# Will this change to a Trainium2 kernel pass its check?

The kernel runs 3 model parts in a row (swinl, vae, smol135) on the 8 cores of one Trainium2 chip. It is written with Tile and Bass and kept as a source tree under src/, which a build step joins into one file. The check builds it, runs it in the instruction-level simulator with the race detector on, and compares the outputs with a reference. The source before the change passes.

## The change

~~~diff
--- a/src/schedule.py
+++ b/src/schedule.py
@@ -140,19 +140,20 @@
     total = {r: sum(s.get(r, 0) for s in sent) for r in range(v_config.IN)}
     return lambda: settle(k, cc, gone, total, [key_board.whole(), value_board.whole()])
 GAPS = dict(
-    projected=(2, 0),
+    projected=(0, 1),
     selected=(0, 0),
-    turned=(2, 0),
-    queued=(2, 0),
-    scored=(1, 0),
+    turned=(0, 2),
+    queued=(0, 0),
+    scored=(3, 0),
     raised=(1, 0),
     weighted=(0, 0),
-    valued=(0, 4),
-    sent=(4, 3),
-    summed=(4, 0),
-    added=(3, 0),
-    hidden=(1, 2),
-    parted=(6, 0),
+    valued=(2, 0),
+    mixed=(0, 4),
+    sent=(5, 0),
+    summed=(0, 0),
+    added=(1, 0),
+    hidden=(3, 0),
+    parted=(11, 0),
 )
 def smol(k, settle_positions):
     work = Filler({name: pieces for name, (pieces, _) in GAPS.items()})
@@ -160,7 +161,7 @@
     def gap(name):
         work.gap(name)
         if count := GAPS[name][1]:
-            consts.warm(k, k.ps("v_pTp").bitcast(F32), count)
+            consts.warm(k, k.ps("m_mid2" if k.arena.now == len(STEPS) - 1 else "v_s1")[:], count)
     every = own.tray(k).whole()
     with block(k, [k.sb("m_mixes")[:], k.sb("m_parts")[:], every], 2 + len(own.SENDERS)) as cc:
         mixes_landed, parts_landed, *rows_landed = cc.sems
@@ -178,6 +179,7 @@
         m_attend.mix(k, cc, mixes_landed)
         k.step("m_mlp")
         m_qkv.tokens(k)
+        gap("mixed")
         gap("sent")
         k.nc.scalar.preload_act_table_set("silu_and_others")
         m_mlp.project(k, gap)
--- a/src/vae/own.py
+++ b/src/vae/own.py
@@ -31,7 +31,7 @@
     score = [each(lambda k, j, i=i: _products(k, i, j), range(2)) for i in range(2)]
     low, soft = each(_maximum, range(2)), each(_weights, range(2))
     scale, turned = each(_scale, range(2)), each(_turn, range(2))
-    out = [*score[0], *score[1], low[0], soft[0], low[1], soft[1], scale[0], turned[0], scale[1], turned[1]]
+    out = [*score[0], low[0], soft[0], *score[1], low[1], soft[1], scale[0], turned[0], scale[1], turned[1]]
     out += each(_sums, range(KT)) + each(_mix, range(KT))
     return out + each(_project, range(KT)) + each(_rows, range(2))
 def _halves(k, i):
~~~

## Review

The change re-spaces filler pieces and warm matmuls in src/schedule.py, changes the PSUM tile the warm matmuls write, and reorders score pieces in src/vae/own.py. How does the second half of src/schedule.py use GAPS, STEPS and the warm target?

~~~text
$ cat -n src/schedule.py | sed -n '125,202p'
125	        tail.part(k, cc, parts_landed)
126	        own.fetch_keys(k, key_board)
127	        stream.behind(k.sb("v_part"))
128	        own.stage_values(k, value_board)
129	        keys.drain()
130	        own.queries(k)
131	        tail.base(k)
132	        busy(1)
133	        tail.combine(k, lambda: k.nc.vector.memset(gate, 0.0), busy)
134	        k.nc.gpsimd.memset(gate, 0.0)
135	        k.step("m_pre")
136	        sent.append(share(k, cc, value_board, values_landed, gone))
137	    own.fetch_values(k, value_board)
138	    s_store.store(k, rows)
139	    settle_rows()
140	    total = {r: sum(s.get(r, 0) for s in sent) for r in range(v_config.IN)}
141	    return lambda: settle(k, cc, gone, total, [key_board.whole(), value_board.whole()])
142	GAPS = dict(
143	    projected=(2, 0),
144	    selected=(0, 0),
145	    turned=(2, 0),
146	    queued=(2, 0),
147	    scored=(1, 0),
148	    raised=(1, 0),
149	    weighted=(0, 0),
150	    valued=(0, 4),
151	    sent=(4, 3),
152	    summed=(4, 0),
153	    added=(3, 0),
154	    hidden=(1, 2),
155	    parted=(6, 0),
156	)
157	def smol(k, settle_positions):
158	    work = Filler({name: pieces for name, (pieces, _) in GAPS.items()})
159	    work.add(*own.pieces(k))
160	    def gap(name):
161	        work.gap(name)
162	        if count := GAPS[name][1]:
163	            consts.warm(k, k.ps("v_pTp").bitcast(F32), count)
164	    every = own.tray(k).whole()
165	    with block(k, [k.sb("m_mixes")[:], k.sb("m_parts")[:], every], 2 + len(own.SENDERS)) as cc:
166	        mixes_landed, parts_landed, *rows_landed = cc.sems
167	        k.step("m_in")
168	        cache.pad_scores(k)
169	        m_qkv.run(k, gap)
170	        k.step("m_attn")
171	        m_attend.scores(k, gap)
172	        m_attend.turn_weights(k)
173	        m_attend.shares(k)
174	        gap("weighted")
175	        m_attend.values(k)
176	        gap("valued")
177	        m_attend.spread_shares(k)
178	        m_attend.mix(k, cc, mixes_landed)
179	        k.step("m_mlp")
180	        m_qkv.tokens(k)
181	        gap("sent")
182	        k.nc.scalar.preload_act_table_set("silu_and_others")
183	        m_mlp.project(k, gap)
184	        m_mlp.hidden(k, gap)
185	        m_mlp.down(k, cc, parts_landed)
186	        settle_positions()
187	        gap("parted")
188	        assert not work.pieces
189	        own.send(k, cc, rows_landed)
190	    own.store(k)
191	    m_mlp.finish(k)
192	def run(tc, ins, outs):
193	    arena = Arena(STEPS, all_buffers())
194	    with ExitStack() as stack:
195	        arena.open(tc, stack)
196	        s_qkv.blank_keys(tc.nc, arena.sbuf("s_k"))
197	        k = Kit(tc, ins, outs, arena)
198	        stream = Stream(k, ins["swinl_b_o"].rearrange("(a c) -> a c", a=1)[:, 0:32])
199	        with tc.manual_schedule():
200	            prepare(k, stream)
201	            swinl(k, stream)
202	            smol(k, vae(k, stream))
~~~

What are STEPS and the order of phases in the first part of src/schedule.py?

~~~text
$ cat -n src/schedule.py | sed -n '1,70p'
1	from contextlib import ExitStack
2	import numpy as np
3	from src.common import consts
4	from src.common.arena import Arena
5	from src.common.base import F32, Kit
6	from src.common.exchange import block, settle, share
7	from src.common.filler import Filler
8	from src.common.stream import Stream
9	from src.common.stream import plan as stream_plan
10	from src.smol import attend as m_attend
11	from src.smol import cache
12	from src.smol import config as m_config
13	from src.smol import mlp as m_mlp
14	from src.smol import plan as m_plan
15	from src.smol import qkv as m_qkv
16	from src.swinl import attention, mix, proj
17	from src.swinl import mlp as s_mlp
18	from src.swinl import norm as s_norm
19	from src.swinl import plan as s_plan
20	from src.swinl import qkv as s_qkv
21	from src.swinl import store as s_store
22	from src.swinl.config import GROUPS
23	from src.vae import config as v_config
24	from src.vae import conv, own, tail
25	from src.vae import norm as v_norm
26	from src.vae import plan as v_plan
27	from src.vae import qkv as v_qkv
28	STEPS = (
29	    *("s_begin", "s_norm", "s_qkv", "s_attn", "s_last", "s_end", "s_swap", "s_mlp"),
30	    *("v_gn1", "v_conv1", "v_conv2", "v_gn3", "v_tail"),
31	    *("m_pre", "m_in", "m_attn", "m_mlp"),
32	)
33	EDGES = np.array(v_config.EDGES, np.float32)
34	PAIRS = m_config.SEQ * m_config.KV
35	def all_buffers():
36	    return consts.plan("s_begin", "m_mlp") + stream_plan("s_begin", "m_mlp") + s_plan.plan() + v_plan.plan() + m_plan.plan()
37	def prepare(k, stream):
38	    k.nc.scalar.preload_act_table_set("natural_log_exp_and_others")
39	    s_plan.COLS.blank(k, k.nc.gpsimd)
40	    m_plan.COLS.blank(k, k.nc.gpsimd)
41	    stream.run(s_plan.first_loads(k))
42	    consts.build(k)
43	    consts.warm(k, k.ps("s_warm")[:], 10)
44	    s_qkv.prepare(k)
45	    proj.seed(k)
46	    stream.run(s_plan.attention_loads(k))
47	    consts.build_edge(k, k.nc.inline_tensor(EDGES, name="edges"))
48	    s_plan.own_rows(k)
49	    stream.run(s_plan.mlp_loads(k))
50	    stream.run(v_plan.small_loads(k) + m_plan.COLS.loads(k))
51	def swinl(k, stream):
52	    k.step("s_norm")
53	    s_norm.run(k)
54	    with ExitStack() as stack:
55	        pairs = []
56	        attention.run(k, lambda: pairs.append(stack.enter_context(mix.exchange(k))))
57	        mix.swap(k, *pairs)
58	    k.step("s_swap")
59	    for i in range(2):
60	        proj.mine(k, i, [GROUPS - 1])
61	    s_plan.LATE.turn(k)
62	    s_plan.last_bias(k)
63	    proj.theirs(k)
64	    stream.behind(k.sb("s_send")[:, GROUPS - 1])
65	    proj.norm(k)
66	    k.nc.scalar.preload_act_table_set("gelu_apprx_tanh_and_others")
67	    k.step("s_mlp")
68	    loads_ahead(k, stream)
69	    s_mlp.run(k)
70	    s_mlp.evacuate(k, 1)
~~~

STEPS ends with m_mlp, so the warm target is m_mid2 there and v_s1 before. How does the arena in src/common/arena.py place tiles, and what does arena.now mean when a tile is fetched by name?

~~~text
$ cat -n src/common/arena.py | sed -n '1,69p'
1	from math import prod
2	from src.common.base import BF, F32, size_of
3	SBUF_BYTES = 204 * 1024
4	BANK_BYTES = 2048
5	BANKS = 8
6	class Buf:
7	    space, unit = "sbuf", 64
8	    def __init__(self, name, shape, dtype, first, last):
9	        self.name, self.shape, self.dtype, self.first, self.last = name, list(shape), dtype, first, last
10	        self.units = -(-prod(self.shape[1:]) * size_of(dtype) // self.unit)
11	class Bank(Buf):
12	    space, unit = "psum", BANK_BYTES
13	    def __init__(self, name, shape, dtype, first, last, at=None):
14	        super().__init__(name, shape, dtype, first, last)
15	        self.at = at
16	def first_fit(bufs, span, limit):
17	    placed = []
18	    hand = [b for b in bufs if getattr(b, "at", None) is not None]
19	    rest = sorted((b for b in bufs if b not in hand), key=lambda b: -b.units * (1 + span(b)[1] - span(b)[0]))
20	    start = {}
21	    for b in hand + rest:
22	        lo, hi = span(b)
23	        busy = sorted((s, s + n) for s, n, l, h in placed if l <= hi and lo <= h)
24	        at = getattr(b, "at", None)
25	        if at is None:
26	            at = 0
27	            for s, e in busy:
28	                if s - at >= b.units:
29	                    break
30	                at = max(at, e)
31	        assert at + b.units <= limit, f"{b.name}: no room ({at + b.units} of {limit} units)"
32	        placed.append((at, b.units, lo, hi))
33	        start[b.name] = at
34	    return start
35	class Arena:
36	    def __init__(self, steps, bufs):
37	        self.order, self.now = {s: i for i, s in enumerate(steps)}, 0
38	        span = self.span
39	        self.bufs = {b.name: b for b in bufs}
40	        assert len(self.bufs) == len(bufs), [b.name for b in bufs if self.bufs[b.name] is not b]
41	        sb = [b for b in bufs if b.space == "sbuf"]
42	        self.start = first_fit(sb, span, SBUF_BYTES // Buf.unit)
43	        self.start |= first_fit([b for b in bufs if b.space == "psum"], span, BANKS)
44	        self.high = max(self.start[b.name] + b.units for b in sb) * Buf.unit
45	        self.tiles, self.pools = {}, {}
46	    def span(self, b):
47	        return self.order[b.first], self.order[b.last]
48	    def step(self, name):
49	        assert self.order[name] >= self.now, name
50	        self.now = self.order[name]
51	    def open(self, tc, stack):
52	        self.pools["sbuf"] = stack.enter_context(tc.sbuf_pool(name="arena", bufs=1))
53	        self.pools["psum"] = stack.enter_context(tc.psum_pool(name="banks", bufs=1))
54	    def _tile(self, name, space):
55	        b = self.bufs[name]
56	        first, last = self.span(b)
57	        assert b.space == space and first <= self.now <= last, f"{name} in step {list(self.order)[self.now]}"
58	        if name not in self.tiles:
59	            at = self.start[name] * b.unit
60	            self.tiles[name] = self.pools[space].tile(b.shape, b.dtype, name=name, offset=at)
61	        return self.tiles[name]
62	    def sbuf(self, name):
63	        return self._tile(name, "sbuf")
64	    def psum(self, name):
65	        return self._tile(name, "psum")
66	def sb(name, shape, first, last, dtype=BF):
67	    return Buf(name, shape, dtype, first, last)
68	def ps(name, shape, first, last, dtype=F32, at=None):
69	    return Bank(name, shape, dtype, first, last, at)
~~~

The arena refuses a tile outside its steps. For a tile without at, first_fit picks units that are free of the tiles placed before whose steps meet its own; a tile with at goes where it is told, with no such test. What does each piece of src/vae/own.py read and write, and in which order?

~~~text
$ cat -n src/vae/own.py | sed -n '1,80p'
1	from src.common.base import ALU, BF, FN
2	from src.common.exchange import Board, Tray, copies_at, post, to_root_apart
3	from src.common.products import accumulate, channels
4	from src.common.softmax import low, weights
5	from src.common.turns import turn, turn_tiles
6	from src.vae import qkv
7	from src.vae.config import CH, IN, KT, LAST, N, ROWS, TILE, TILES
8	from src.vae.plan import COLS
9	FULL = 512
10	def _keys(row):
11	    return row.rearrange("(p f) -> p f", p=128)
12	def _values(row):
13	    return row.rearrange("(i p c) -> p i c", i=2, p=TILE)
14	def boards(k):
15	    return Board(k, "keys", 128 * KT * N, IN, BF), Board(k, "values", N * CH, IN, BF)
16	def stage_keys(k, board):
17	    post(k, board, _keys, k.sb("v_k")[:].rearrange("p t n -> p (t n)"))
18	def stage_values(k, board):
19	    post(k, board, _values, k.sb("v_v")[:])
20	def fetch_keys(k, board):
21	    copies_at(k, range(IN), [(k.sb("v_ks")[:].rearrange("p r t n -> p r (t n)"), board.whole().rearrange("r (p f) -> p r f", p=128))])
22	def fetch_values(k, board):
23	    rows = board.whole().rearrange("r (n c) -> (r n) c", c=CH)[:ROWS].rearrange("(j p) c -> p j c", p=128)
24	    half = TILES // 2
25	    copies_at(k, range(IN), [(k.sb("v_vs")[:, part], rows[:, part]) for part in (slice(0, half), slice(half, TILES))])
26	def queries(k):
27	    for o in range(KT):
28	        qkv.own_queries(k, o, k.ps(f"v_vp{o % 2}")[:, :N])
29	def pieces(k):
30	    each = lambda work, items: [lambda x=x: work(k, x) for x in items]
31	    score = [each(lambda k, j, i=i: _products(k, i, j), range(2)) for i in range(2)]
32	    low, soft = each(_maximum, range(2)), each(_weights, range(2))
33	    scale, turned = each(_scale, range(2)), each(_turn, range(2))
34	    out = [*score[0], *score[1], low[0], soft[0], low[1], soft[1], scale[0], turned[0], scale[1], turned[1]]
35	    out += each(_sums, range(KT)) + each(_mix, range(KT))
36	    return out + each(_project, range(KT)) + each(_rows, range(2))
37	def _halves(k, i):
38	    rest = ROWS - FULL
39	    return k.ps("v_s2" if i else "v_s0")[:TILE], k.ps("v_s1")[:TILE, i * rest : (i + 1) * rest]
40	def _products(k, i, j):
41	    full = FULL // N
42	    cut = FULL - full * N
43	    parts = [(slice(0, full), slice(0, N)), (slice(full, full + 1), slice(0, cut))]
44	    if j:
45	        parts = [(slice(full, full + 1), slice(cut, N)), (slice(IN - 1, IN), slice(0, LAST))]
46	    at, out = 0, _halves(k, i)[j]
47	    for cores, rows in parts:
48	        keys = lambda t: k.sb("v_ks")[:, cores, t, rows]
49	        shape = keys(0).shape
50	        acc = out[:, at : at + shape[1] * shape[2]].rearrange("p (r f) -> p r f", f=shape[2])
51	        accumulate(k, acc, [(k.sb("v_q")[:, t, i * TILE : (i + 1) * TILE], keys(t)) for t in range(KT)])
52	        at += shape[1] * shape[2]
53	def _maximum(k, i):
54	    soft = k.sb("v_soft")[:, i]
55	    for j, part in enumerate(_halves(k, i)):
56	        low(k, soft[:, j : j + 1], part)
57	    k.nc.vector.tensor_tensor(out=soft[:, 0:1], in0=soft[:, 0:1], in1=soft[:, 1:2], op=ALU.min)
58	def _weights(k, i):
59	    p, soft = k.sb("v_p")[:, i], k.sb("v_soft")[:, i]
60	    for j, part in enumerate(_halves(k, i)):
61	        out = p[:, j * FULL : j * FULL + part.shape[1]]
62	        weights(k, out, part, soft[:, 0:1], soft[:, j + 1 : j + 2])
63	def _scale(k, i):
64	    nc, p, total = k.nc, k.sb("v_p")[:, i], k.sb("v_soft")[:, i, 1:3]
65	    nc.vector.tensor_add(out=total[:, 0:1], in0=total[:, 0:1], in1=total[:, 1:2])
66	    nc.vector.reciprocal(out=total[:, 0:1], in_=total[:, 0:1])
67	    nc.vector.tensor_scalar(out=p, in0=p, scalar1=total[:, 0:1], scalar2=None, op0=ALU.mult)
68	def _turn(k, i):
69	    acc = k.ps("v_pTp")[:, : TILES * TILE].rearrange("p (j q) -> p j q", q=TILE)
70	    turn_tiles(k, lambda j: acc[:, j, :], k.sb("v_p")[:, i])
71	    k.nc.vector.tensor_copy(out=k.sb("v_pT")[:, :, i * TILE : (i + 1) * TILE], in_=acc)
72	def _place(k, bank, part):
73	    return k.ps(f"v_s{bank % 3}")[:, part * N : (part + 1) * N]
74	def _sum(k, o):
75	    return _place(k, o, o // 3)
76	def _projected(k, o):
77	    return _place(k, o + 1, 2 - o // 3)
78	def _sums(k, o):
79	    vs, pT = k.sb("v_vs"), k.sb("v_pT")
80	    accumulate(k, _sum(k, o), [(vs[:, j, o * 128 : (o + 1) * 128], pT[:, j, :]) for j in range(TILES)])
~~~

The gap function calls work.gap by name. How does src/common/filler.py take pieces, and does it require each name to be visited?

~~~text
$ cat -n src/common/filler.py | sed -n '1,12p'
1	class Filler:
2	    def __init__(self, gaps=None):
3	        self.pieces, self.gaps = [], dict(gaps or {})
4	    def add(self, *pieces):
5	        self.pieces += pieces
6	    def run(self, count):
7	        for _ in range(min(count, len(self.pieces))):
8	            self.pieces.pop(0)()
9	    def gap(self, name):
10	        self.run(self.gaps.pop(name))
11	    def drain(self):
12	        self.run(len(self.pieces))
~~~

The smol tiles are planned in src/smol/plan.py. Which steps does each of them live in?

~~~text
$ cat -n src/smol/plan.py | sed -n '1,80p'
1	from src.common.arena import ps, sb
2	from src.common.base import BF, F32, PARTS, SHARD
3	from src.common.stream import Load
4	from src.common.vectors import Columns
5	from src.smol.config import CH, COLS as WIDTH, DH, G, HC, HP, KT, KV, PAIRS, QKV, SEQ, TILES, TOK
6	from src.vae.plan import COLS as BESIDE
7	COLS = Columns(
8	    "m",
9	    [("smol135_g_a", 128), ("smol135_g_m", 128), ("smol135_cos", 32), ("smol135_sin", 32)],
10	    {"smol135_g_a": CH, "smol135_g_m": CH, "smol135_cos": 32, "smol135_sin": 32},
11	    twice=("smol135_cos", "smol135_sin"),
12	    beside=BESIDE,
13	)
14	def shards():
15	    cache = {f"smol135_{n}_past": (SHARD, None, None, None) for n in "kv"}
16	    return cache | {f"smol135_w_{n}": (None, SHARD) for n in ("gate", "up")} | {"smol135_w_down": (SHARD, None)}
17	def plan():
18	    pairs = SEQ * KV
19	    out = COLS.plan("s_begin", "v_gn1", "m_mlp")
20	    out += [
21	        sb("m_wqkv", [PARTS, KT, QKV], "s_mlp", "m_in"),
22	        sb("m_wo", [PARTS, 2, G, CH], "s_mlp", "m_mlp"),
23	        sb("m_wgu", [PARTS, KT, 2 * HC], "s_mlp", "m_mlp"),
24	        sb("m_wd", [HP, 2, CH], "s_mlp", "m_mlp"),
25	        *[sb(f"m_k{i}", [PARTS, TILES, DH], "s_mlp", "m_pre") for i in range(pairs)],
26	        sb("m_kT", [PARTS, pairs, PAIRS * 128], "v_gn1", "m_attn"),
27	        sb("m_knew", [PARTS, pairs], "v_gn1", "m_attn"),
28	        sb("m_v", [PARTS, pairs, TILES, DH], "s_mlp", "m_attn"),
29	        sb("m_rot", [DH, 2, DH], "v_gn1", "m_in"),
30	        sb("m_sel", [TOK, SEQ], "v_gn1", "m_in"),
31	        sb("m_stack", [PARTS, 32], "v_gn1", "m_attn"),
32	        sb("m_q", [PARTS, pairs, 64], "v_gn1", "m_attn"),
33	        sb("m_vnew", [PARTS, pairs * DH], "v_gn1", "m_attn"),
34	        sb("m_xg", [PARTS, KT, TOK], "m_in", "m_in"),
35	        sb("m_sq", [PARTS, 4, TOK], "m_in", "m_in"),
36	        sb("m_rms", [TOK, 4], "m_in", "m_mlp", F32),
37	        sb("m_x", [TOK, CH], "m_mlp", "m_mlp"),
38	        sb("m_qkv", [TOK, QKV], "m_in", "m_in"),
39	        sb("m_own", [DH, 12, SEQ], "m_in", "m_in"),
40	        sb("m_p", [PARTS, WIDTH], "m_attn", "m_attn"),
41	        sb("m_pT", [PARTS, 6, 128], "m_attn", "m_attn"),
42	        sb("m_max", [PARTS, 4], "m_attn", "m_attn", F32),
43	        sb("m_side", [1, 8, 128], "m_attn", "m_attn", F32),
44	        sb("m_weight", [PARTS, 32], "m_attn", "m_attn"),
45	        sb("m_pv", [PARTS, pairs * DH], "m_attn", "m_attn"),
46	        sb("m_mix", [PARTS, SEQ, 2, G], "v_gn1", "m_mlp"),
47	        sb("m_mixes", [PARTS, 8, 2 * SEQ * G], "v_gn1", "m_mlp"),
48	        sb("m_mid", [TOK, CH], "m_mlp", "m_mlp", F32),
49	        sb("m_midb", [TOK, CH], "m_mlp", "m_mlp"),
50	        sb("m_junk", [TOK, CH], "m_mlp", "m_mlp"),
51	        sb("m_midT", [PARTS, KT, TOK], "m_mlp", "m_mlp"),
52	        sb("m_gate", [TOK, HC], "m_mlp", "m_mlp", F32),
53	        sb("m_hid", [TOK, HC], "m_mlp", "m_mlp"),
54	        sb("m_hidT", [HP, 2, TOK], "m_mlp", "m_mlp"),
55	        sb("m_part", [PARTS, KT * TOK], "v_gn1", "m_mlp", F32),
56	        sb("m_parts", [PARTS, 8, KT * TOK], "v_gn1", "m_mlp", F32),
57	        sb("m_sum", [PARTS, KT, TOK], "m_mlp", "m_mlp", F32),
58	        sb("m_out", [TOK, CH], "m_mlp", "m_mlp"),
59	        *[ps(f"m_kTp{i}", [PARTS, 4, 128], "v_gn1", "m_pre", BF) for i in range(2)],
60	        *[ps(f"m_qkvp{i}", [PARTS, 512], "m_in", "m_in") for i in range(2)],
61	        ps("m_small", [PARTS, 512], "m_in", "m_in"),
62	        ps("m_s", [PARTS, 2, 512], "m_in", "m_attn", at=6),
63	        ps("m_pTp", [PARTS, 6, 128], "m_attn", "m_attn", BF),
64	        ps("m_few", [PARTS, 512], "m_attn", "m_attn"),
65	        ps("m_o", [64, 2, 512], "m_mlp", "m_mlp"),
66	        ps("m_turn2", [PARTS, 1024], "m_mlp", "m_mlp", BF),
67	        ps("m_mid2", [PARTS, 512], "m_mlp", "m_mlp"),
68	    ]
69	    return out
70	def _tall(out, src):
71	    return [(out[:, 0:4], src[0:512, :].rearrange("(t p) c -> p t c", p=PARTS)), (out[:64, 4], src[512:576, :])]
72	def projection_loads(k):
73	    ins, at, copies = k.ins, 0, []
74	    for n in "qkv":
75	        w = ins[f"smol135_w_{n}"]
76	        copies += _tall(k.sb("m_wqkv")[:, :, at : at + w.shape[1]], w)
77	        at += w.shape[1]
78	    return [Load("m_wqkv", copies)]
79	def mlp_loads(k):
80	    gu, ins = k.sb("m_wgu"), k.ins
~~~

The vae tiles are planned in src/vae/plan.py. Which steps and banks does v_s1 have, and which tiles share its bank?

~~~text
$ cat -n src/vae/plan.py | sed -n '1,80p'
1	from src.common.arena import ps, sb
2	from src.common.base import BF, F32, PARTS
3	from src.common.stream import Load
4	from src.common.vectors import Columns
5	from src.vae.config import CH, HALO, IN, KT, N, ROWS, STATS, TAIL, TILE, TILES
6	VECTORS = ("g_r1", "b_r1", "g_r2", "b_r2", "g_at", "b_at", "b_q", "b_k", "b_v", "b_o")
7	COLS = Columns("v", [(f"vae_{n}", 128) for n in VECTORS], {f"vae_{n}": CH for n in VECTORS})
8	def norm_plan():
9	    tail = KT * TAIL
10	    return [
11	        sb("v_bn", [PARTS, KT, 2, 6], "v_gn1", "v_gn3", F32),
12	        sb("v_square", [PARTS, KT * 4], "v_gn1", "v_gn3", F32),
13	        sb("v_send1", [PARTS, STATS + 8], "v_gn1", "v_conv1", F32),
14	        sb("v_recv1", [PARTS, 10, STATS + 8], "s_begin", "v_conv1", F32),
15	        sb("v_send2", [PARTS, STATS], "v_conv1", "v_conv1", F32),
16	        sb("v_recv2", [PARTS, 8, STATS], "s_begin", "v_conv1", F32),
17	        sb("v_send3", [PARTS, STATS + tail], "v_conv2", "v_gn3", F32),
18	        sb("v_recv3", [PARTS, 8, STATS + tail], "s_begin", "v_tail", F32),
19	        sb("v_sum", [PARTS, 2 * KT], "v_gn1", "v_gn3", F32),
20	        sb("v_coef", [PARTS, 5, KT], "v_gn1", "v_gn3", F32),
21	        ps("v_mean", [PARTS, 2 * KT], "v_gn1", "v_gn3"),
22	        ps("v_warm", [PARTS, 512], "v_gn1", "v_tail"),
23	    ]
24	def conv_plan():
25	    return [
26	        sb("v_x", [PARTS, KT, N + 2 * HALO], "s_mlp", "v_conv2"),
27	        *[sb(f"v_h1_{t}", [PARTS, N + 4], "v_gn1", "v_conv1") for t in range(KT)],
28	        sb("v_brows1", [2, CH], "s_begin", "v_conv1"),
29	        sb("v_brows2", [1, CH], "s_begin", "v_conv2"),
30	        sb("v_y1", [PARTS, KT, N + 2], "v_conv1", "v_conv2", F32),
31	        *[sb(f"v_h2_{t}", [PARTS, N + 2], "v_conv1", "v_conv2") for t in range(KT)],
32	        sb("v_x3", [PARTS, KT, N], "v_conv2", "m_mlp", F32),
33	    ] + [ps(f"v_c{o}", [PARTS, 256], "v_conv1", "v_conv2") for o in range(KT)]
34	def tail_plan():
35	    return [
36	        sb("v_h3t", [PARTS, KT, TAIL], "v_gn3", "v_tail"),
37	        sb("v_qt", [PARTS, KT, TAIL], "v_gn3", "v_tail"),
38	        sb("v_xbt", [PARTS, KT, TAIL], "v_tail", "v_tail", F32),
39	        sb("v_bqs", [PARTS, KT], "v_gn1", "m_mlp", F32),
40	        sb("v_keymask", [1, N], "s_begin", "v_tail"),
41	        sb("v_pt", [TAIL, N], "v_tail", "v_tail"),
42	        sb("v_ptT", [TILE, 2, TAIL], "v_tail", "v_tail"),
43	        sb("v_part", [TAIL, CH // 2 + 2], "v_tail", "v_tail", F32),
44	        sb("v_parts", [TAIL, 8, CH // 2 + 2], "s_begin", "v_tail", F32),
45	        sb("v_share", [TAIL, 4, IN], "v_tail", "v_tail", F32),
46	        sb("v_diag", [TAIL, IN, TAIL], "v_tail", "v_tail"),
47	        sb("v_mixt", [PARTS, KT, TAIL], "v_tail", "v_tail"),
48	        sb("v_yt", [PARTS, KT, TAIL], "v_tail", "m_mlp"),
49	        ps("v_qtp", [PARTS, 3, KT, TAIL], "v_gn3", "v_tail"),
50	        ps("v_st", [TILE, 512], "v_tail", "v_tail"),
51	        ps("v_ot", [TAIL, CH], "v_tail", "v_tail"),
52	    ]
53	def own_plan():
54	    return [
55	        sb("v_q", [PARTS, KT, N], "v_tail", "m_mlp"),
56	        sb("v_k", [PARTS, KT, N], "v_gn3", "m_mlp"),
57	        sb("v_v", [TILE, 2, CH], "v_gn3", "m_mlp"),
58	        sb("v_ks", [PARTS, IN, KT, N], "v_gn1", "m_mlp"),
59	        sb("v_vs", [PARTS, TILES, CH], "v_conv1", "m_mlp"),
60	        sb("v_p", [TILE, 2, ROWS], "m_in", "m_mlp"),
61	        sb("v_soft", [TILE, 2, 3], "m_in", "m_mlp", F32),
62	        sb("v_pT", [PARTS, TILES, N], "m_in", "m_mlp"),
63	        sb("v_mixT", [PARTS, KT, N], "m_in", "m_mlp"),
64	        sb("v_yT", [PARTS, KT, N], "m_in", "m_mlp"),
65	        sb("v_all", [TILE, IN, 2, CH], "m_pre", "m_mlp"),
66	        sb("v_y", [TILE, 2, CH], "m_pre", "m_mlp"),
67	        *[ps(f"v_s{i}", [PARTS, 512], "m_in", "m_mlp", at=i + i // 2) for i in range(3)],
68	        ps("v_pTp", [PARTS, 1024], "m_attn", "m_mlp", BF, at=2),
69	    ]
70	def plan():
71	    out = COLS.plan("s_begin", "v_gn1", "m_mlp")
72	    out += [sb(f"v_wc{i}", [PARTS, 3, KT, CH], "s_mlp", f"v_conv{i}") for i in (1, 2)]
73	    out += [sb(f"v_w{n}", [PARTS, KT, CH], "s_mlp", dict(k="v_gn3", v="v_tail").get(n, "m_mlp")) for n in "qkvo"]
74	    out += [sb("v_h3", [PARTS, KT, N], "v_gn3", "m_mlp"), *[ps(f"v_kp{i}", [PARTS, 512], "v_gn3", "v_gn3") for i in range(2)], *[ps(f"v_vp{i}", [PARTS, CH], "v_tail", "v_tail") for i in range(2)]]
75	    return out + norm_plan() + conv_plan() + tail_plan() + own_plan()
76	def small_loads(k):
77	    rows = [[k.ins["vae_b_c1c"].rearrange("(a c) -> a c", a=1), k.ins["vae_time"][0:1, :]], [k.ins["vae_b_c2c"].rearrange("(a c) -> a c", a=1)]]
78	    out = [Load(f"v_brows{i}", [(k.sb(f"v_brows{i}")[j : j + 1], src) for j, src in enumerate(of)]) for i, of in enumerate(rows, 1)]
79	    return COLS.loads(k) + out
80	def _tall(src):
~~~

The printed lines give v_pTp bank 2 from m_attn on, and the warm matmuls no longer write it. Hazards: (a) _turn may read v_pTp bytes unwritten, (b) products of half 1 now follow readers of half 0 in the bank of v_s1, (c) activation table, (d) piece count. How large are ROWS, TILE and TILES?

~~~text
$ cat -n src/vae/config.py | sed -n '1,14p'
1	ROWS, CH, GROUPS = 768, 512, 32
2	EPS, SCALE = 1e-6, 0.044194174
3	N = 160
4	TILE = 80
5	TILES = ROWS // 128
6	IN = 5
7	LAST = ROWS - (IN - 1) * N
8	KT = CH // 128
9	TAIL = 16
10	HALO = 2
11	LOWEST = -3.0e38
12	STATS = 2 * KT * 4
13	PART = LAST // 2
14	EDGES = tuple((float(r > 0), float(r < IN - 1), (N - LAST) / LAST * (r < IN - 1), (r < IN - 1) / PART) for r in range(8))
~~~

Hazard (a), an unwritten read of v_pTp, depends on the turn helper. Does turn_tiles write full 128 partitions for a partial last tile?

~~~text
$ grep -rnE . src/common/turns.py
1:def turn(k, out, x, eye="eye"):
2:    n = x.shape[0]
3:    k.nc.tensor.transpose(out, x, k.sb(eye)[:n, :n])
4:def turn_tiles(k, out, x, n=None):
5:    for c in range(n or x.shape[1] // 128):
6:        turn(k, out(c), x[:, c * 128 : (c + 1) * 128])
~~~

Tiles are 6 times 80 columns turned from 128-column blocks, so _turn writes all of what it copies, and (a) is closed by src/vae/own.py lines 68 to 71. Hazard (b) needs the readers of the halves. Which engines do low and weights in src/common/softmax.py use?

~~~text
$ grep -rnE . src/common/softmax.py
1:from src.common.base import ALU, AX, FN
2:def low(k, out, scores):
3:    k.nc.vector.tensor_reduce(out=out, in_=scores, axis=AX.X, op=ALU.max, negate=True)
4:def weights(k, out, scores, minus_max, total):
5:    k.nc.scalar.activation(out=out, in_=scores, func=FN.Exp, bias=minus_max, accum_out=total)
6:def part_weights(k, out, minus_max, lowest):
7:    k.nc.scalar.activation(out=out, in_=minus_max, func=FN.Exp, bias=lowest, scale=-1.0)
~~~

Exp in src/common/softmax.py line 5 stays ahead of the table preload, since the gap sent precedes line 182 of src/schedule.py; (c) is closed. For (b), what do the docs say of one engine writing and another reading in one PSUM bank?

~~~text
$ grep -rnE '[Bb]ank.*(same|collision|conflict|concurrent|read|zero)|zero.?region|pending.zero|same.*bank' docs
(library or docs, not printed)
~~~

The docs grep pointed to docs/trainium-docs/programming-models/02-tile.md line 303: Tile serialises same-bank pairs in one tensor, unless both are matmuls or PE transposes. For (b), which same-bank pairs does the page order within a tensor near that line?

~~~text
$ cat -n docs/trainium-docs/programming-models/02-tile.md | sed -n '300,326p'
(library or docs, not printed)
~~~

By that line Tile orders two same-bank accesses within one tensor unless both are matmuls or PE transposes, so (b) is closed: weights on scalar against later matmuls into v_s1 keeps a wait. Is any of the four hazards strong enough to fail the check?

## Verdict

1. The change re-spaces the vae pieces, moves the warm matmuls from v_pTp to v_s1 (before m_mlp) or m_mid2, and puts low[0] and soft[0] ahead of score[1].
2. Count: own.pieces gives 12 listed, then _sums 4, _mix 4, _project 4, and _rows 2, which is 26. New gaps: 3+1+2+5+1+3+11 = 26, so the assert before own.send holds.
3. v_pTp: _turn fills 6 blocks of 80 columns over 128 partitions and copies the same range, so it needs no warm write. Its gap lies in m_mlp, inside its span.
4. v_s1: _products(1, 1) now follows _maximum(0) and _weights(0) on the other 256 columns of that bank. Outside a `tile_critical` body, Tile serialises same-bank pairs of two engines in one tensor, bytes aside.
5. m_mid2: warmed after the step m_mlp begins, inside its span.
6. Exp of _weights(1) runs in gap sent, before the silu preload. Program order stays producer first: sums in hidden and parted follow both turns.
7. The bank of v_s1 before m_in was not worked out. The heaviest risk, step 4, likely holds.

Forecast: passes.

## The check

~~~text
tile_stack_swinl_vae_smol135.py: 38 modules, 1884 lines
Relative error of output 0 in the simulator: 4.282e-03
Relative error of output 1 in the simulator: 4.728e-03
Relative error of output 2 in the simulator: 5.682e-03
1 passed
~~~

## What the pass rests on

The check passed, with relative errors 4.282e-03, 4.728e-03 and 5.682e-03, so none of the hazards fired. Notes on step 2 of the trace: both of its sums come to 26, and the list of 26 pieces stands. Is the choice of m_mid2 in the step m_mlp what keeps the scores in v_s1 intact?

The new gap mixed runs 4 warm matmuls while v_s1 columns 256 to 511 still hold the scores of _products(1, 1), whose readers _maximum(1) and _weights(1) come in gap sent. Choosing m_mid2 in m_mlp guards those scores. With v_s1 chosen, each matmul of ones over 128 partitions writes 128.0 on all 512 columns. Half 1 then reads 128.0 in place of its scores on the last 256 keys, with every access still ordered.

~~~diff
--- a/src/schedule.py
+++ b/src/schedule.py
@@ -161,7 +161,7 @@
     def gap(name):
         work.gap(name)
         if count := GAPS[name][1]:
-            consts.warm(k, k.ps("m_mid2" if k.arena.now == len(STEPS) - 1 else "v_s1")[:], count)
+            consts.warm(k, k.ps("v_s1")[:], count)
     every = own.tray(k).whole()
     with block(k, [k.sb("m_mixes")[:], k.sb("m_parts")[:], every], 2 + len(own.SENDERS)) as cc:
         mixes_landed, parts_landed, *rows_landed = cc.sems
~~~

The build and the race detector accept it. Output 1 fails the comparison; outputs 0 and 2 keep 4.282e-03 and 5.682e-03.

~~~text
tile_stack_swinl_vae_smol135.py: 38 modules, 1884 lines
Relative error of output 0 in the simulator: 4.282e-03
Relative error of output 1 in the simulator: 1.062e-01
Relative error of output 2 in the simulator: 5.682e-03
E   AssertionError: relative error 1.061700e-01 > 2e-2 in output 1
E   assert 0.1061700209508611 < 0.02
1 failed
~~~

## Why

In src/schedule.py the changed warm matmuls write v_s1 in gaps projected and turned, and m_mid2 in gap mixed. The six pieces of src/vae/own.py run in scored, raised and valued end with _products(1, 1), so at mixed v_s1 columns 256 to 511 hold its scores, which _maximum(1) and _weights(1) read in gap sent. With v_s1 warmed at mixed instead, output 1 had relative error 1.062e-01 against a limit of 2e-2, while outputs 0 and 2 kept their errors. The error figure does not show which rows went wrong, and the runs do not isolate the reordered score pieces. In these runs, the kernel held where the warm matmuls of the gaps wrote a tile with no values still to be read, and failed where they overwrote scores awaiting their readers.

Read before the verdict: src/schedule.py:125-202, src/schedule.py:1-70, src/common/arena.py:1-69, src/vae/own.py:1-80, src/common/filler.py:1-12, src/smol/plan.py:1-80, src/vae/plan.py:1-80, src/vae/config.py:1-14, docs/trainium-docs/programming-models/02-tile.md:300-326.
